# Will this change to a Trainium2 kernel pass its check?

The kernel runs 3 model parts in a row (loftr, wavlm, wan) on the 8 cores of one Trainium2 chip. It is written with Tile and Bass and kept as a source tree under src/, which a build step joins into one file. The check builds it, runs it in the instruction-level simulator with the race detector on, and compares the outputs with a reference. The source before the change passes.

## The change

~~~diff
--- a/src/common/exchange.py
+++ b/src/common/exchange.py
@@ -25,7 +25,12 @@
         self.sent[self.open_name] = self.sent[name] = self.cc.last_trigger
     def wait(self, *names):
         for name in names:
-            wait = self.cc.wait_inc(*self.incs.pop(name), acquire=[self._all(name)])
+            sem, inc = self.incs.pop(name)
+            if name in ("loftr.mix_in", "wavlm.hT", "wavlm.mix_all", "wavlm.h2T", "wavlm.parts_01", "wavlm.parts_23", "wan.xT"):
+                for _ in range(7):
+                    self.cc.wait_inc(sem, inc // 8, block_collective=True)
+                inc //= 8
+            wait = self.cc.wait_inc(sem, inc, acquire=[self._all(name)])
             self.arrived.setdefault(self.open_name, wait)
             self.arrived[name] = wait
     def close(self):
~~~

## Review

For seven names the diff splits the one wait in src/common/exchange.py into seven waits of an eighth plus a last one with the acquire. Around the hunk: where are self.incs filled, on which semaphore, and what does the acquire cover?

~~~text
$ cat -n src/common/exchange.py | sed -n '1,60p'
1	from src.common.types import BF16, CORES
2	GROUP = [list(range(CORES))]
3	class Exchange:
4	    def __init__(self, k, buffers, shared):
5	        self.k, self.buffers, self.shared = k, buffers, shared
6	        self.arrived = {}
7	        self.sent = {}
8	        self.open_name = None
9	    def open(self, name, stream=None):
10	        k = self.k
11	        for b in self.buffers[name]:
12	            k.live[b] = self._in_hbm(b) if b in self.shared else k.sbuf(b)
13	        outs = [self._all(b) for b in self.buffers[name]]
14	        self.open_name, self.block = name, k.tc.collective(replica_groups=GROUP, shared_outs=outs, sems=len(outs), stream=stream)
15	        self.cc = self.block.__enter__()
16	        self.incs = {b: (sem, 0) for b, sem in zip(self.buffers[name], self.cc.sems)}
17	    def _in_hbm(self, name):
18	        return self.k.nc.dram_tensor(name.replace(".", "_"), list(self.shared[name]), BF16, addr_space="Shared")
19	    def _all(self, name):
20	        return self.k.live[name][:, :] if name in self.shared else self.k.live[name][:]
21	    def send(self, buf, form, src, dst=None, **more):
22	        name = self.buffers[self.open_name][buf] if isinstance(buf, int) else buf
23	        dst, (sem, inc) = self.k.live[name][:] if dst is None else dst, self.incs[name]
24	        self.incs[name] = sem, inc + self.cc.remote_dma_broadcast_einops(dst, src, remote_sem=sem, **form, **more)
25	        self.sent[self.open_name] = self.sent[name] = self.cc.last_trigger
26	    def wait(self, *names):
27	        for name in names:
28	            wait = self.cc.wait_inc(*self.incs.pop(name), acquire=[self._all(name)])
29	            self.arrived.setdefault(self.open_name, wait)
30	            self.arrived[name] = wait
31	    def close(self):
32	        self.wait(*self.incs)
33	        self.block.__exit__(None, None, None)
34	        self.open_name = None
35	SLOTS = dict(repeat="R p c -> S p R c")
36	ROWS = dict(repeat="R (j t) c -> S (R j) t c")
37	TILE_MAJOR_ROWS = dict(repeat="R (t j) c -> S (R j) t c")
38	SWAP_COLUMNS = dict(rearrange="R p S c -> S p R c")
39	SWAP_ROWS = dict(rearrange="R (S j) c -> S (R j) c")
40	SWAP_TILE_ROWS = dict(rearrange="R (S j) t c -> S (R j) t c")
41	def gather(k, name, src):
42	    k.exchange.send(name + "_hbm", SLOTS, src, k.live[name + "_hbm"][:, :].rearrange("p (r c) -> p r c", r=CORES))
43	def fetch(k, name):
44	    k.live[name] = tile = k.sbuf(name)
45	    k.nc.sync.dma_start(out=tile[:].rearrange("p r c -> p (r c)"), in_=k.live[name + "_hbm"][:, :])
46	def by_token(rows, tiles):
47	    return rows[:, :].rearrange("(t m) c -> m t c", t=tiles)
48	def store(k, queue, out, rows):
49	    n = out.shape[1] // 2
50	    with k.tc.If(k.pids[queue] == 0):
51	        for at in (slice(0, n), slice(n, 2 * n)):
52	            queue.dma_start(out=out[:, at], in_=rows[:, at])
~~~

Lines 16-30 show that inc is the sum of the returns of remote_dma_broadcast_einops on one sem per buffer, and the acquire covers the whole buffer. Where do the libraries define wait_inc, block_collective and the return of the broadcast?

~~~text
$ grep -rnE 'def wait_inc|block_collective|def remote_dma_broadcast|def collective\b' lib/concourse
(library or docs, not printed)
~~~

The grep pointed to lib/concourse/tile.py lines 607-806 for wait_inc and the slot rules. From line 727: what executes for each form of the wait, and does the final one count cumulatively?

~~~text
$ cat -n lib/concourse/tile.py | sed -n '727,806p'
(library or docs, not printed)
~~~

The same grep listed lines 607-716 of lib/concourse/tile.py, with the text on tokens and slots. What state does a collective keep on its semaphores?

~~~text
$ cat -n lib/concourse/tile.py | sed -n '600,679p'
(library or docs, not printed)
~~~

Lines 746-806 of lib/concourse/tile.py show that an executing wait is a Pool wait for the semaphore to reach its count and holds this collective's later sends, with a stated group deadlock if one belongs to the set. Where in src/ are the exchanges opened, sent on, waited for and closed?

~~~text
$ grep -rnE 'exchange\.|Exchange\(|gather\(k|arrived|\.sent\b|mix_in|parts_(01|23)|wan\.xT|mix_all' src
src/wan/mlp.py:74:                k.exchange.send(f"wan.parts_{tile}", SWAP_ROWS, t[f"wan.part_{tile}"][:], sizes=dict(j=16))
src/wan/mlp.py:77:        k.exchange.wait(f"wan.parts_{tile}")
src/wan/mlp.py:85:        k.exchange.send(name, dict(repeat="R (h j) c -> S (R j) (h c)"), y[tile::4, :], to, sizes=dict(h=2))
src/wan/mlp.py:98:    k.exchange.wait("wan.y_01")
src/wan/mlp.py:101:    k.exchange.close()
src/wan/rope.py:17:        k.exchange.send(f"wan.{name}_all", dict(repeat="R p c -> S (R p) c"), src[0:1, :], dst[0:8, :])
src/wan/rope.py:28:    k.mark("wan.stats arrived", one)
src/wan/plan.py:56:    Buf("wan.xT", (8, 6 * TOKENS), BF16, "wavlm.mlp", "wan.v"),
src/wan/plan.py:57:    Buf("wan.xTv", (6, 512), BF16, "wan.qk", "wan.attn"),
src/wan/plan.py:75:    Buf("wan.mix_all", (16, TOKENS), BF16, "wavlm.mlp", "wan.out"),
src/wan/plan.py:106:    "wan.x": ("wan.xT", "wan.stat_k_all", "wan.cstat_all", "wan.stat_q_all", "wan.mod/b", "wan.cv_hbm", "wan.ck_hbm", "wan.mix_all"),
src/wan/mod.py:25:    k.exchange.send("wan.mod/" + part, SLOTS, k.live["wan.mod_own/" + part][:], all_cores)
src/wan/mod.py:28:    after(k.tc, k.exchange.sent["wan.mod/b"], k.exchange.sent["wan.stats arrived"], "the statistics have the DMA engines to themselves")
src/wan/enter.py:18:    k.exchange.send(0, SLOTS, x[:].rearrange("p j c -> p (j c)"))
src/wan/enter.py:19:    k.exchange.wait("wan.xT")
src/wan/enter.py:24:        k.exchange.send("wavlm.y_all", ROWS, t["wavlm.y"][p, :], rows, sizes=dict(t=4, j=16), exact_deps=True)
src/wan/memory.py:51:    k.exchange.send(f"wan.{name}_hbm", SLOTS, src[:].rearrange("p a c -> p (a c)"), dst[:, :].rearrange("p (r c) -> p r c", r=8))
src/wan/memory.py:57:        after(k.tc, load, k.exchange.sent["wan.mix_all"], "the exchange has the DMA engines to itself")
src/wan/attention.py:52:    received = k.live["wan.mix_all"][:].rearrange("p (r h) t -> p r (h t)", h=2)
src/wan/attention.py:53:    k.exchange.send("wan.mix_all", SWAP_COLUMNS, a.mix[:].rearrange("p s h t -> p s (h t)"), received)
src/wan/load.py:5:    Load("wan.w_mod/a", share=(384, 0)), Load("wan.w_ck", own=256), Load("wan.w_cv", own=256, gate="wavlm.mix_all"), Load("wan.w_k", own=256),
src/wan/load.py:9:    Load("wan.w_cq|3", gate="wan.mix_all"), *(Load(f"wan.w_co|{q}") for q in (0, 2, 1, 3)),
src/wan/qkv.py:7:    k.live["wan.xTv"] = out = k.sbuf("wan.xTv")
src/wan/qkv.py:8:    k.nc.vector.tensor_copy(out[:].rearrange("p k (r t) -> p k r t", r=8), by_feature(k.live["wan.xT"], 6))
src/wan/qkv.py:13:    xT, n, ps = by_feature(t["wan.xT"], 6), 2 * "qk".index(name) + h, k.psum([128, 512])
src/wan/qkv.py:27:    one, w, xTv = k.consts.ident[0:1, 0:1].to_broadcast([1, 128]), t["wan.w_vf"], t["wan.xTv"]
src/wan/out.py:29:    project, lhs = Project(k, "o"), [(f, t["wan.mix_all"][:, f, :]) for f in range(TILES)]
src/wan/out.py:68:        gather(k, "wan.h2" + "ab"[c], h2[:, c, :])
src/wavlm/mlp.py:38:        k.exchange.send("wavlm.parts_" + pair, SWAP_TILE_ROWS, part[:], sizes=dict(j=16))
src/wavlm/plan.py:23:    Buf("wavlm.mix_all", (8, TOKENS), BF16, "loftr.attn", "wavlm.out"),
src/wavlm/plan.py:37:EXCHANGES = {"wavlm.h2": ("wavlm.h2T", "wavlm.parts_01", "wavlm.parts_23", "wan.mod/a")}
src/wavlm/attention.py:53:    k.exchange.send("wavlm.mix_all", SWAP_COLUMNS, a.mix[:])
src/wavlm/attention.py:54:    k.exchange.close()
src/wavlm/out.py:10:    mix, w, rows, ps = t["wavlm.mix_all"], t["wavlm.w_o"], t["wavlm.rows"], k.psum([128, HALF])
src/wavlm/out.py:22:    k.exchange.send(0, SLOTS, h2[:].rearrange("p j h t -> p (j h t)"))
src/schedule.py:5:from src.common.steps import arrived, batch, close, fetched, fill, ident, load, make_pairs, opened, other_tables, step, tables, turn_vectors, vectors_of
src/schedule.py:45:        wavlm_out.gather_rows, arrived("wavlm.h2T"),
src/schedule.py:63:        step(rope.send_stats, "stat_q"), arrived("wan.stat_k_all", "wan.cstat_all", "wan.stat_q_all"),
src/schedule.py:73:        arrived("wan.cv_hbm", "wan.ck_hbm"), load("wan.w_cq|3"), memory.fetch, close,
src/schedule.py:87:    "wan.down": (arrived("loftr.y_all"), arrived("wavlm.y_all"), mlp.output, wavlm_mlp.output, wan_mlp.down),
(64 lines in all)
~~~

The partial counts raise a second question: does the race detector or a documented rule accept a Pool wait that a subset of unordered peer increments can meet?

~~~text
$ grep -rnE '[Ss]emaphore race|partial (count|wait)|different increments|subset of|ambiguous|intermediate (value|count)|wait_inc' docs
(library or docs, not printed)
~~~

The grep gives lines 18-19 of src/wan/enter.py (send, then wait in an open collective) and the arrived and close steps of src/schedule.py; docs (05-dma-engines.md, line 152) say of a DMA's 16 completion increments that a count short of 16 leaves open which bytes are there, but the partial waits acquire none. In what order do the opens, sends and waits of the named buffers stand?

~~~text
$ cat -n src/schedule.py | sed -n '25,92p'
25	    "loftr.qkv": (attention.heads,),
26	    "loftr.attn": (
27	        attention.attend, opened("loftr.y"),
28	    ),
29	    "loftr.out": (
30	        mlp.out_projection, load("loftr.w_mdown:1", "wavlm.w_q", "wavlm.w_k", "wavlm.w_v"),
31	        batch("tables", "sync", other_tables, wavlm_load.positions), fill(1),
32	    ),
33	    "loftr.up": (tables(GELU), mlp.up),
34	    "loftr.down": (mlp.down, tables(LOGS), mlp.rows, turn_vectors, fill(2)),
35	    "wavlm.qkv": (
36	        load("wavlm.w_o", "wavlm.w_up", "wavlm.w_down", "wan.w_mod/a", "wan.w_ck"),
37	        batch("memory", "sync", wan_load.memory, wan_load.angles), wavlm_qkv.qkv,
38	    ),
39	    "wavlm.attn": (
40	        wavlm_attention.attend, load("wan.w_cv", "wan.w_k"),
41	        opened("wavlm.h2"), wavlm_load.gains, fill(1),
42	    ),
43	    "wavlm.out": (wavlm_out.out_projection,),
44	    "wavlm.gather": (
45	        wavlm_out.gather_rows, arrived("wavlm.h2T"),
46	        tables(EXPS), mod.silu, memory.columns, wavlm_out.residual_rows, load("wan.w_q", "wan.w_mod:0/b", "wan.w_v"), step(mod.modulation, "a"),
47	        step(mod.send, "a"), memory.keys, make_pairs, tables(GELU), fill(1.5),
48	    ),
49	    "wavlm.mlp": (wavlm_mlp.mlp, close, opened("wan.x"), tables(LOGS)),
50	    "wan.mod": (memory.values, load("wan.w_mod:1/b", "wan.w_o|0"), rope.tables, fill(1.4)),
51	    "wan.memory": (),
52	    "wavlm.reduce": (step(wavlm_mlp.reduce, fold.gain_and_bias),),
53	    "wavlm.end": (),
54	    "wan.x": (enter.enter,),
55	    "wan.values": (
56	        step(fold.weights, "k"), step(fold.weights, "q"), load("wan.w_o|1", "wan.w_o|2"), fold.column_biases, step(mod.modulation, "b"), step(fold.weights, "v"), fold.row_bias,
57	        fill(2.4),
58	    ),
59	    "wan.qk": (
60	        wan_qkv.rows_copy, step(wan_qkv.project, "k", 0), step(wan_qkv.project, "k", 1), step(wan_qkv.stats, "k"), step(rope.turn, "k", 0),
61	        step(rope.send_stats, "stat_k", "cstat"),
62	        step(wan_qkv.project, "q", 0), step(rope.turn, "k", 1), step(wan_qkv.project, "q", 1), step(wan_qkv.stats, "q"), step(rope.turn, "q", 0),
63	        step(rope.send_stats, "stat_q"), arrived("wan.stat_k_all", "wan.cstat_all", "wan.stat_q_all"),
64	        load("wan.w_o|3", "wan.w_cq|0", "wan.w_cq|2", "wan.w_cq|1"), enter.residual,
65	    ),
66	    "wan.v": (
67	        step(rope.turn, "q", 1), step(wan_qkv.values, (0, 1, 2)), rope.key_scale, memory.key_roots, step(rope.scale_key, 0),
68	        step(rope.scale_key, 1),
69	    ),
70	    "wan.rope": (rope.query_scale, mod.send_late),
71	    "wan.attn": (wan_attention.attend,),
72	    "wan.gates": (
73	        arrived("wan.cv_hbm", "wan.ck_hbm"), load("wan.w_cq|3"), memory.fetch, close,
74	        load("wan.w_co|0", "wan.w_co|2", "wan.w_co|1", "wan.w_co|3", "wan.w_up|0", "wan.w_up|2", "wan.w_up|1", "wan.w_up|3"),
75	        opened("wan.h2"), fill(3), mod.gate2, step(mod.gain, 4),
76	    ),
77	    "wan.out": (wan_out.out_projection,),
78	    "wan.queries": (cross.queries,),
79	    "wan.cross": (cross.cross,),
80	    "wan.crossout": (wan_out.cross_out,),
81	    "wan.gather": (
82	        wan_out.gather_rows, close, fetched("wan.h2a", "wan.h2b"), load("wan.w_down"),
83	        opened("wan.parts"), mlp.send_output, enter.send_output, tables(GELU),
84	        mod.gate5, wan_mlp.bias_rows, fill(3.5),
85	    ),
86	    "wan.up": (wan_mlp.up, wan_mlp.residual),
87	    "wan.down": (arrived("loftr.y_all"), arrived("wavlm.y_all"), mlp.output, wavlm_mlp.output, wan_mlp.down),
88	    "wan.reduce": (wan_mlp.reduce,),
89	    "wan.end": (wan_mlp.output,),
90	}
91	def run(tc, ins, outs):
92	    with (
~~~

The same grep did not show streams or the buffer lists of the loftr exchanges. Where is a stream named, where do collectives open or close, and where are steps arrived, opened and close defined?

~~~text
$ grep -rnE 'stream|\.open\(|\.close\(|\.wait\(|\.send\(|def (arrived|opened|close|batch)|EXCHANGES|wait_inc|tc\.collective|rebase|remote_dma|entry=|num_sems' src
src/wan/mlp.py:74:                k.exchange.send(f"wan.parts_{tile}", SWAP_ROWS, t[f"wan.part_{tile}"][:], sizes=dict(j=16))
src/wan/mlp.py:77:        k.exchange.wait(f"wan.parts_{tile}")
src/wan/mlp.py:85:        k.exchange.send(name, dict(repeat="R (h j) c -> S (R j) (h c)"), y[tile::4, :], to, sizes=dict(h=2))
src/wan/mlp.py:98:    k.exchange.wait("wan.y_01")
src/wan/mlp.py:101:    k.exchange.close()
src/wan/rope.py:17:        k.exchange.send(f"wan.{name}_all", dict(repeat="R p c -> S (R p) c"), src[0:1, :], dst[0:8, :])
src/wan/plan.py:105:EXCHANGES = {
src/wan/mod.py:25:    k.exchange.send("wan.mod/" + part, SLOTS, k.live["wan.mod_own/" + part][:], all_cores)
src/wan/enter.py:18:    k.exchange.send(0, SLOTS, x[:].rearrange("p j c -> p (j c)"))
src/wan/enter.py:19:    k.exchange.wait("wan.xT")
src/wan/enter.py:24:        k.exchange.send("wavlm.y_all", ROWS, t["wavlm.y"][p, :], rows, sizes=dict(t=4, j=16), exact_deps=True)
src/wan/memory.py:51:    k.exchange.send(f"wan.{name}_hbm", SLOTS, src[:].rearrange("p a c -> p (a c)"), dst[:, :].rearrange("p (r c) -> p r c", r=8))
src/wan/attention.py:23:            memory.send(self.k, "cv")
src/wan/attention.py:24:            memory.send(self.k, "ck")
src/wan/attention.py:53:    k.exchange.send("wan.mix_all", SWAP_COLUMNS, a.mix[:].rearrange("p s h t -> p s (h t)"), received)
src/wan/load.py:2:from src.common.stream import Load
src/wavlm/mlp.py:38:        k.exchange.send("wavlm.parts_" + pair, SWAP_TILE_ROWS, part[:], sizes=dict(j=16))
src/wavlm/plan.py:37:EXCHANGES = {"wavlm.h2": ("wavlm.h2T", "wavlm.parts_01", "wavlm.parts_23", "wan.mod/a")}
src/wavlm/attention.py:53:    k.exchange.send("wavlm.mix_all", SWAP_COLUMNS, a.mix[:])
src/wavlm/attention.py:54:    k.exchange.close()
src/wavlm/load.py:6:from src.common.stream import Load
src/wavlm/out.py:22:    k.exchange.send(0, SLOTS, h2[:].rearrange("p j h t -> p (j h t)"))
src/schedule.py:13:EXCHANGES = {**loftr_plan.EXCHANGES, **wavlm_plan.EXCHANGES, **wan_plan.EXCHANGES}
src/schedule.py:98:        k = Kernel(tc, ins, outs, pool, psum, scratch, PLAN, LOADS, EXCHANGES, SHARED)
src/common/stream.py:33:        self.ring = [k.tc.alloc_semaphore(f"stream{i}") for i in range(RING)]
src/common/steps.py:3:    return lambda k: k.stream.issue(*names)
src/common/steps.py:4:def opened(name, stream=None):
src/common/steps.py:5:    return lambda k: k.exchange.open(name, stream)
src/common/steps.py:10:def batch(name, queue, *adders, gate=""):
src/common/steps.py:19:def close(k):
src/common/steps.py:20:    k.exchange.close()
src/common/steps.py:21:def arrived(*names):
src/common/steps.py:22:    return lambda k: k.exchange.wait(*names)
src/common/exchange.py:9:    def open(self, name, stream=None):
src/common/exchange.py:14:        self.open_name, self.block = name, k.tc.collective(replica_groups=GROUP, shared_outs=outs, sems=len(outs), stream=stream)
src/common/exchange.py:24:        self.incs[name] = sem, inc + self.cc.remote_dma_broadcast_einops(dst, src, remote_sem=sem, **form, **more)
src/common/exchange.py:28:            wait = self.cc.wait_inc(*self.incs.pop(name), acquire=[self._all(name)])
src/common/exchange.py:31:    def close(self):
src/common/exchange.py:32:        self.wait(*self.incs)
src/common/exchange.py:42:    k.exchange.send(name + "_hbm", SLOTS, src, k.live[name + "_hbm"][:, :].rearrange("p (r c) -> p r c", r=CORES))
(50 lines in all)
~~~

Lines 21-24 of src/common/exchange.py leave open what one broadcast returns, which decides whether inc // 8 is exact. Which lines of the libraries define the increment of a broadcast, and may a semaphore wait use a partial count?

~~~text
$ grep -rnE 'broadcast_local_sem_inc|broadcast_remote_sem_inc|remote_sem_inc|semaphore race|SemaphoreRace|sem_race|ambiguous wait' lib/concourse
(library or docs, not printed)
~~~

The schedule shows wan.x is one collective from line 49 to the close on line 73, with wan.xT waited for before later sends; no stream is named by an opened step on lines 25-92. The grep pointed to lib/concourse/race_detector.pyi line 42 for SemaphoreRace: what does the detector require of a wait value?

~~~text
$ cat -n lib/concourse/race_detector.pyi | sed -n '1,75p'
(library or docs, not printed)
~~~

The last docs grep gave only line 152 of 05-dma-engines.md on intermediate counts. Do the docs describe how the race detector treats a wait that a subset of unordered increments satisfies?

~~~text
$ grep -rnE '[Rr]ace detector|race_detector|SemaphoreRace|[Ss]emaphore.{0,40} race|unordered increment|which increments' docs
(library or docs, not printed)
~~~

The stub names SemaphoreRace at line 42 without a rule, and the docs lines did not show one either. Does any library text say how a wait for part of the arrivals on one semaphore, out of several senders, is treated?

~~~text
$ grep -rnE 'partial (count|sum|arrival)|part of (the|its) arrivals|any (subset|sender|peer)|make up the count|made up the count|(not|n'"'"'t) (know|say|tell|prove)[a-z]* which (sender|peer|core|DMA|send|of)|[Ss]emaphore race|race detector.{0,60}(wait|semaphore|increment)|whose (order|increments)|several (senders|peers)|intermediate (count|value)' lib/concourse
(library or docs, not printed)
~~~

The last search failed on a malformed pattern and showed nothing, so the detector's rule for a partial count stays open. Closed by lines: the acquire remains on the last wait, and the traced send of wan.xT precedes its wait. Open: whether inc divides by 8, and the Pool order across the other engines. The hazard that weighs most is seven executing waits on counts that several senders may meet. Does the check report it?

## Verdict

1. The change puts seven executing Pool waits, each of inc // 8, ahead of the acquiring wait for seven named buffers. Line 28 of src/common/exchange.py had one non-executing marker for the full inc.
2. Data: the acquire of the whole buffer stays on the last wait, whose cumulative count equals inc if inc divides by 8. The broadcast return comes from remote_sem_inc (lib/concourse/tile.py 1009), whose value was not read, so this is open, but likely divisible with eight senders.
3. Deadlock: executing waits hold this collective's later sends (tile.py 746-773). For wan.xT the send is line 18 of src/wan/enter.py and the wait line 19; the wavlm.h2 sends stand before its close in src/schedule.py 43-49. No later send of the same set was seen. The order of Pool against other engines was not read; a block is unlikely because the sends seen stand before the waits that count them, and the schedule is likely the same on each core.
4. Semaphore: lines 16 and 24 of exchange.py give one semaphore per buffer, which counts sends of the peers that nothing orders among themselves. The full count needs each arrival, so it was unambiguous. A wait at one eighth, two eighths and so on can be met by different senders' increments.
5. That is the risk that weighs most. The detector has a SemaphoreRace class (race_detector.pyi line 42), but its rule was not read, so the hazard is open and weighed as likely firing.

Forecast: semaphore race.

## The check

~~~text
tile_stack_loftr_wavlm_wan.py: 47 modules, 2109 lines
E   concourse.bass_interp.WorkerRaceCondition: Worker process crashed during simulation: 1 (exit code 1), 3 (exit code 1), 5 (exit code 1)
E   Worker 1 raised bass_rust.SemaphoreRace: Pool (I-599) waits for semaphore $113 collective_0_88 >= 2, which can be met by core 4 (I-594) (incremented it to 2) and also by core 0 (I-594) (incremented it to 6): on hardware the wait may pass after either.
E   (The other workers' errors are in this exception's `raised`, and on stderr.)
1 failed
~~~

## Finding the cause

The check answered the open hazard: SemaphoreRace on a Pool wait for collective_0_88 >= 2, which increments to 2 or to 6 can meet. Which waits and semaphores does check.log name, and did the other workers raise the same on other counts?

~~~text
$ grep -rnE 'SemaphoreRace|I-594|I-599|waits for semaphore|exchange.py|wait_inc|enter.py|steps.py' check.log
29:bass_rust.SemaphoreRace: Pool (I-599) waits for semaphore $113 collective_0_88 >= 2, which can be met by core 4 (I-594) (incremented it to 2) and also by core 2 (I-594) (incremented it to 4): on hardware the wait may pass after either.
43:bass_rust.SemaphoreRace: Pool (I-599) waits for semaphore $113 collective_0_88 >= 2, which can be met by core 4 (I-594) (incremented it to 2) and also by core 2 (I-594) (incremented it to 4): on hardware the wait may pass after either.
57:bass_rust.SemaphoreRace: Pool (I-599) waits for semaphore $113 collective_0_88 >= 2, which can be met by core 4 (I-594) (incremented it to 2) and also by core 0 (I-594) (incremented it to 6): on hardware the wait may pass after either.
72:E   Worker 1 raised bass_rust.SemaphoreRace: Pool (I-599) waits for semaphore $113 collective_0_88 >= 2, which can be met by core 4 (I-594) (incremented it to 2) and also by core 0 (I-594) (incremented it to 6): on hardware the wait may pass after either.
~~~

The diff names loftr.mix_in and wavlm.hT besides the buffers already located. In which exchange are those two sent, since a full executing wait must stand behind their own sends?

~~~text
$ grep -rnE 'mix_in|wavlm\.hT|loftr\.y"|def wait|exchange\.(send|wait|close)|collective' src/loftr
src/loftr/mlp.py:14:    w, mix, rows, x = t["loftr.w_o"], t["loftr.mix_in"], t["loftr.rows"], t["loftr.x"]
src/loftr/mlp.py:81:    k.exchange.send(0, SLOTS, yT[:].rearrange("p k t -> p (k t)"))
src/loftr/mlp.py:82:    k.exchange.wait("wavlm.hT")
src/loftr/mlp.py:85:    t["loftr.y"], all_columns = k.sbuf("loftr.y"), k.sbuf("loftr.yT_all")
src/loftr/mlp.py:91:        nc.vector.tensor_copy(t["loftr.y"][:, CHUNKS[c]], turned[:])
src/loftr/mlp.py:93:    k.exchange.send("loftr.y_all", TILE_MAJOR_ROWS, k.live["loftr.y"][:], by_token(k.live["loftr.y_all"], TILES), sizes=dict(t=TILES, j=16))
src/loftr/plan.py:26:    Buf("loftr.mix_in", (8, TOKENS), BF16, "start", "loftr.out"),
src/loftr/plan.py:32:    Buf("loftr.y", (D,), BF16, "loftr.down", "wan.up", rows=TOKENS),
src/loftr/plan.py:36:EXCHANGES = {"loftr.mix": ("loftr.mix_in",), "loftr.y": ("wavlm.hT", "wavlm.mix_all")}
src/loftr/attention.py:121:    k.exchange.send(0, SWAP_COLUMNS, a.mix[:])
src/loftr/attention.py:122:    k.exchange.close()
~~~

The diff's hunk in src/common/exchange.py now stands in src/. What is the exact text of the changed wait?

~~~text
$ cat -n src/common/exchange.py | sed -n '20,40p'
20	        return self.k.live[name][:, :] if name in self.shared else self.k.live[name][:]
21	    def send(self, buf, form, src, dst=None, **more):
22	        name = self.buffers[self.open_name][buf] if isinstance(buf, int) else buf
23	        dst, (sem, inc) = self.k.live[name][:] if dst is None else dst, self.incs[name]
24	        self.incs[name] = sem, inc + self.cc.remote_dma_broadcast_einops(dst, src, remote_sem=sem, **form, **more)
25	        self.sent[self.open_name] = self.sent[name] = self.cc.last_trigger
26	    def wait(self, *names):
27	        for name in names:
28	            sem, inc = self.incs.pop(name)
29	            if name in ("loftr.mix_in", "wavlm.hT", "wavlm.mix_all", "wavlm.h2T", "wavlm.parts_01", "wavlm.parts_23", "wan.xT"):
30	                for _ in range(7):
31	                    self.cc.wait_inc(sem, inc // 8, block_collective=True)
32	                inc //= 8
33	            wait = self.cc.wait_inc(sem, inc, acquire=[self._all(name)])
34	            self.arrived.setdefault(self.open_name, wait)
35	            self.arrived[name] = wait
36	    def close(self):
37	        self.wait(*self.incs)
38	        self.block.__exit__(None, None, None)
39	        self.open_name = None
40	SLOTS = dict(repeat="R p c -> S p R c")
~~~

The log shows three reports of one wait, Pool I-599 on collective_0_88 >= 2, met after increments to 2, 4 or 6; lines 28-33 of src/common/exchange.py hold the split. It did not show the buffer's name. The patch keeps an executing Pool wait for the seven names, now on the full count: does it pass?

SemaphoreRace names Pool I-599, which waits for collective_0_88 >= 2. Each report has core 4's I-594 raising the semaphore to 2; the other increment named is core 2's to 4 in some and core 0's to 6 in another. That fits 2 per send, from senders that nothing orders. In src/common/exchange.py line 24 puts all senders of a buffer on one semaphore. The changed line 31 issues seven executing waits, each of inc // 8, and the first asks for 2. More than one sender can supply that 2, so the wait does not say whose data arrived. Before the change one marker at the full inc needed each sender's increment and was unambiguous. The loop in lines 30-31 sets the race off; line 32 only makes the last wait add the remaining eighth. The acquire in line 33 is not at fault. One executing wait on the full inc removes the partial counts.

~~~diff
--- a/src/common/exchange.py
+++ b/src/common/exchange.py
@@ -26,11 +26,8 @@
     def wait(self, *names):
         for name in names:
             sem, inc = self.incs.pop(name)
-            if name in ("loftr.mix_in", "wavlm.hT", "wavlm.mix_all", "wavlm.h2T", "wavlm.parts_01", "wavlm.parts_23", "wan.xT"):
-                for _ in range(7):
-                    self.cc.wait_inc(sem, inc // 8, block_collective=True)
-                inc //= 8
-            wait = self.cc.wait_inc(sem, inc, acquire=[self._all(name)])
+            executes = name in ("loftr.mix_in", "wavlm.hT", "wavlm.mix_all", "wavlm.h2T", "wavlm.parts_01", "wavlm.parts_23", "wan.xT")
+            wait = self.cc.wait_inc(sem, inc, acquire=[self._all(name)], block_collective=executes)
             self.arrived.setdefault(self.open_name, wait)
             self.arrived[name] = wait
     def close(self):
~~~

The SemaphoreRace on collective_0_88 should be gone, because each wait now needs the increments of all eight senders. The check likely passes. The remaining risk is a Pool order in which an executing wait holds work that a peer needs, which would show as a deadlock.

~~~text
tile_stack_loftr_wavlm_wan.py: 47 modules, 2106 lines
Relative error of output 0 in the simulator: 3.004e-03
Relative error of output 1 in the simulator: 8.288e-03
Relative error of output 2 in the simulator: 7.934e-03
1 passed
~~~

## Why

In src/common/exchange.py, send puts a buffer's increments on one semaphore. The change placed seven executing Pool waits of inc // 8 before the acquiring wait of each of seven named buffers. The check raised SemaphoreRace: Pool I-599 waited for collective_0_88 >= 2, which core 4's I-594 could meet at 2 and core 0's at 6. The patch dropped the partial waits and left those buffers one executing wait on the full inc; that version passed. The printed reports do not name the buffer, and the runs do not test the seven waits one by one. In these runs the version with partial waits on a semaphore that several cores increment failed, while one wait per buffer on its full inc held, both before the change and, executing for the seven buffers, in the patch.

Read before the verdict: src/common/exchange.py:1-60, lib/concourse/tile.py:727-806, lib/concourse/tile.py:600-679, src/schedule.py:25-92, lib/concourse/race_detector.pyi:1-75.
